# Will this change to a Trainium2 kernel pass its check?

The kernel runs 3 model parts in a row (aimv2, helium, llama1b) on the 8 cores of one Trainium2 chip. It is written with Tile and Bass and kept as a source tree under src/, which a build step joins into one file. The check builds it, runs it in the instruction-level simulator with the race detector on, and compares the outputs with a reference. The source before the change passes.

## The change

~~~diff
--- a/src/aimv2/attend.py
+++ b/src/aimv2/attend.py
@@ -1,3 +1,4 @@
+from src.aimv2 import config
 from src.common import consts, evac, pe, softmax
 def scores(nc, A, L, R, i):
     for part in (("a_kT", 0), ("a_kT", 1), ("a_qT", i // 2)):
@@ -30,6 +31,7 @@
     out = A.f32(bank)[:, (i % 2) * 128:(i % 2) * 128 + 128]
     return L.pe.up(pe.group(nc, out, ((A["a_v"][:, j, :], A["a_pT"][:, j, tok]) for j in range(4))))
 def hand_over(nc, A, L, R, h, bank, at):
-    out = A["a_mixT"][:, :].rearrange("p (s i t) -> p i s t", s=8, i=4)[:, 2 * h:2 * h + 2, :, :]
-    evac.leave(nc, A, L, R, "dve", bank, at, out, A.f32(bank)[:, 0:256].rearrange("p (i s t) -> p i s t", i=2, s=8))
+    for c in range(2):
+        out = A["a_mixT"][:, :].rearrange("p (s j t) -> p j s t", s=8, j=4)[:, config.BLOCKS.index(2 * h + c), :, :]
+        evac.leave(nc, A, L, R, "dve", bank, at, out, A.f32(bank)[:, c * 128:c * 128 + 128].rearrange("p (s t) -> p s t", s=8))
 
--- a/src/aimv2/close.py
+++ b/src/aimv2/close.py
@@ -17,9 +17,9 @@
     n = output.factor(nc, A, L, R, A[f"a_sq{h}"], A[f"a_rs{h}"][:, :], at, 1024, config.NEXT_EPS)
     L.act.hold(nc.vector, n)
     L.dve.hold(nc.vector, L.dve.n)
-    t, w = 16 - 16 * h, 16 + 16 * h
-    L.dve.up(nc.vector.tensor_tensor(out=A[f"a_u{h}"][:, :, :], in0=A[f"a_y{h}"][:, :, t:t + w],
-                                     in1=A[f"a_rs{h}"][:, t:t + w].unsqueeze(1).to_broadcast((128, 8, w)), op=ALU.mult))
+    w = 32 - 16 * h
+    L.dve.up(nc.vector.tensor_tensor(out=A[f"a_u{h}"][:, :, :], in0=A[f"a_y{h}"][:, :, 0:w],
+                                     in1=A[f"a_rs{h}"][:, 0:w].unsqueeze(1).to_broadcast((128, 8, w)), op=ALU.mult))
     L.dve.last(A[f"a_u{h}"])
 def rows(nc, A, L, R, h):
     n = {}
--- a/src/aimv2/config.py
+++ b/src/aimv2/config.py
@@ -2,6 +2,7 @@
 EPS = 1e-5
 NEXT_EPS = 1e-6
 SCALE = 0.088388348
+BLOCKS = (1, 2, 3, 0)
 F_CHUNKS = ((0, 128), (128, 128), (256, 96))
 TENSORS = [
     ("a_x", (128, 4, 1024), BF), ("a_xr", (64, 1024), BF), ("a_g2", (128, 2, 8), BF), ("a_g", (128, 2, 8), F32),
@@ -19,7 +20,7 @@
         (f"a_hm{_h}", (128, 8, 32), BF), (f"a_hmT{_h}", (128, 8, 8, 32), BF),
         (f"a_sil{_h}", (128, 3, 256), BF), (f"a_hid{_h}", (128, 3, 256), BF),
         (f"a_y{_h}", (128, 8, 32), BF), (f"a_sq{_h}", (128, 8, 32), BF), (f"a_rs{_h}", (128, 32), F32),
-        (f"a_u{_h}", (128, 8, 16 + 16 * _h), BF), (f"a_uT{_h}", (128, 8, 8, 16 + 16 * _h), BF), (f"a_rows{_h}", (32, 2, 1024), BF),
+        (f"a_u{_h}", (128, 8, 32 - 16 * _h), BF), (f"a_uT{_h}", (128, 8, 8, 32 - 16 * _h), BF), (f"a_rows{_h}", (32, 2, 1024), BF),
     ]
     for _p in range(2):
         TENSORS += [(f"a_yp{_h}{_p}", (128, 8, 4, 32), BF), (f"a_rp{_h}{_p}", (128, 8, 4, 32), BF)]
--- a/src/aimv2/loads.py
+++ b/src/aimv2/loads.py
@@ -1,4 +1,5 @@
 from concourse import bass
+from src.aimv2 import config
 from src.common import consts
 def interleaved(w):
     return w[:, :].rearrange("(p k) m -> p k m", k=8)
@@ -16,8 +17,8 @@
            part=A["a_wo"][:, 4 * g:4 * g + 4, :], key=("a_wo", g))
 def second(nc, A, W, ins, pid):
     x = ins["aimv2_x"]
-    for i in range(4):
-        W.load("a_xr", x[bass.ds(pid * 16 + 128 * i, 16), :], part=A["a_xr"][i * 16:(i + 1) * 16, :], key=("a_xr", i))
+    for j, block in enumerate(config.BLOCKS):
+        W.load("a_xr", x[bass.ds(pid * 16 + 128 * block, 16), :], part=A["a_xr"][j * 16:(j + 1) * 16, :], key=("a_xr", j))
 def third(nc, A, W, ins, table):
     W.load("a_wg", interleaved(ins["aimv2_w_gate"]))
     W.load("a_wu", interleaved(ins["aimv2_w_up"]))
--- a/src/aimv2/stages.py
+++ b/src/aimv2/stages.py
@@ -99,15 +99,12 @@
     with K.section(f"aimv2_rows{h}") as (nc, A, L, W, R):
         closing.rows(nc, A, L, R, h)
         L.ends(A, pe=f"a_y{h} consts")
-    if h == 0:
-        K.X.move(K.A["h_x20"][:, 0, :], K.A["a_rows0"][16:32, :, :].rearrange("t c n -> t (c n)"), rearrange="R t (S n) -> S (R t) n",
-                 sizes=dict(S=8))
-    else:
-        K.X.move(K.A["h_x21"][:, :, :], K.A["a_rows1"][:, :, :].rearrange("t c n -> t (c n)"),
-                 rearrange="R (i t) (S n) -> S (R t) i n", sizes=dict(i=2, t=16, S=8))
+    blocks = 2 - h
+    K.X.move(K.A[f"h_x2{h}"][:, :, :], K.A[f"a_rows{h}"][0:16 * blocks, :, :].rearrange("t c n -> t (c n)"),
+             rearrange="R (i t) (S n) -> S (R t) i n", sizes=dict(i=blocks, t=16, S=8))
 def result(K, h):
-    y0, rows = K.A["a_y0A"], K.A[f"a_rows{h}"]
+    y0, rows, blocks = K.A["a_y0A"], K.A[f"a_rows{h}"], config.BLOCKS[2 * h:2 * h + 2]
     def pairs(r):
-        return [(y0[16 * r:16 * r + 16, 2 * h + i, :], rows[16 * i:16 * i + 16, 0, :]) for i in range(2)]
-    K.X.to_first(y0[:, 2 * h:2 * h + 2, :], pairs)
+        return [(y0[16 * r:16 * r + 16, block, :], rows[16 * j:16 * j + 16, 0, :]) for j, block in enumerate(blocks)]
+    K.X.to_first([y0[:, block, :] for block in blocks], pairs)
 
--- a/src/common/exchange.py
+++ b/src/common/exchange.py
@@ -34,7 +34,7 @@
                 self.handle.remote_dma(dst, src, remote_sem=arrived, local_sem=read, pid=to.peer_pid,
                                        routing_id=to.peer_routing_id, dma_engine_mask=to.peer_dma_mask)
             if rank == 0:
-                self.handle.wait_inc(arrived, total, acquire=[out])
+                self.handle.wait_inc(arrived, total, acquire=out)
         sent.append(pairs)
     def close(self):
         self.settle("last")
--- a/src/helium/config.py
+++ b/src/helium/config.py
@@ -6,7 +6,7 @@
     ("h_fq", (128, 8, 256), BF), ("h_fk", (128, 8, 128), BF), ("h_fv", (128, 8, 128), BF),
     ("h_cs", (128, 2, 3, 64), BF), ("h_cs2", (128, 2, 3, 64, 2), BF), ("h_csT", (128, 2, 384), BF),
     ("h_qb", (128, 4, 384), BF), ("h_t2", (128, 3, 384), BF), ("h_qr", (128, 3, 384), BF),
-    ("h_v", (128, 3, 128), BF), ("h_x20", (128, 1, 256), BF), ("h_x21", (128, 2, 256), BF),
+    ("h_v", (128, 3, 128), BF), ("h_x20", (128, 2, 256), BF), ("h_x21", (128, 1, 256), BF),
     ("h_scout", (128, 2, 16), BF), ("h_scoutA", (128, 8, 2, 16), BF), ("h_x3", (128, 2, 16), BF), ("h_x3A", (128, 8, 2, 16), BF),
 ]
 for _i in range(3):
--- a/src/helium/output.py
+++ b/src/helium/output.py
@@ -11,11 +11,11 @@
     L.dve.last(A["h_x3"])
     L.pe.last(A["h_wo"], A["h_scoutA"], A["h_x20"], A["consts"])
 def block(nc, A, L, R, i):
-    bank, x2 = R.take(nc.tensor), A["h_x21" if i else "h_x20"]
+    bank, x2 = R.take(nc.tensor), A[f"h_x2{i // 2}"]
     out = A.f32(bank)[:, 0:256]
     n = L.pe.up(pe.group(nc, out, ((A[f"h_mixA{i}"][:, j // 2, j % 2, :], A["h_wo"][:, j, :]) for j in range(16))))
     L.pe.hold(nc.vector, n)
-    L.dve.up(nc.vector.tensor_tensor(out=A[f"h_y1{i}"][:, :], in0=out, in1=x2[:, max(i - 1, 0), :], op=ALU.add))
+    L.dve.up(nc.vector.tensor_tensor(out=A[f"h_y1{i}"][:, :], in0=out, in1=x2[:, i % 2, :], op=ALU.add))
     R.free(bank, L.dve)
     L.dve.last(A[f"h_y1{i}"], x2)
     L.pe.last(A["h_wo"], A[f"h_mixA{i}"])
--- a/src/helium/qkv.py
+++ b/src/helium/qkv.py
@@ -1,20 +1,14 @@
 from src.common import consts, evac, pe
 HEADS = (("h_fk", 0), ("h_fq", 0), ("h_fq", 128), ("h_fv", 0))
-def pair(nc, A, L, R, part, first, on):
-    w, u = 128 * (1 + part), A[f"a_uT{part}"]
+def pair(nc, A, L, R, i, first, on):
+    u, t, tok = A[f"a_uT{i // 2}"], 16 * (i % 2), slice(i * 128, (i + 1) * 128)
     bank = R.take(nc.tensor)
+    psum = A.f32(bank)[:, 0:256].rearrange("p (c t) -> p c t", c=2)
     for c in range(2):
         name, at = HEADS[first + c]
-        out = A.f32(bank)[:, c * w:(c + 1) * w].rearrange("p (r t) -> p r t", r=8)
-        last = pe.group(nc, out, ((A[name][:, k, at:at + 128], u[:, :, k, :]) for k in range(8)))
-    n = L.pe.up(last)
-    for c in range(2):
-        dst = A["h_qb"][:, first + c, 128 * part:128 * part + w]
-        src = A.f32(bank)[:, c * w:(c + 1) * w]
-        evac.leave(nc, A, L, R, on, bank, n, dst.rearrange("p (i r t) -> p r i t", r=8, t=16),
-                   src.rearrange("p (r i t) -> p r i t", r=8, t=16))
-def values(nc, A, L, R, part):
-    blocks = (0,) if part == 0 else (1, 2)
-    evac.turned(nc, A, L, R, "act", [A["h_qb"][:, 3, i * 128:(i + 1) * 128] for i in blocks], consts.get(A, "ident"),
-                128, 128, A["h_v"][:, blocks[0]:blocks[-1] + 1, :], "p (i e) -> p i e", e=128)
+        last = pe.group(nc, psum[:, c, :].rearrange("p (r t) -> p r t", r=8),
+                        ((A[name][:, k, at:at + 128], u[:, :, k, t:t + 16]) for k in range(8)))
+    evac.leave(nc, A, L, R, on, bank, L.pe.up(last), A["h_qb"][:, first:first + 2, tok], psum)
+def values(nc, A, L, R, i):
+    evac.turned(nc, A, L, R, "act", [A["h_qb"][:, 3, i * 128:(i + 1) * 128]], consts.get(A, "ident"), 128, 128, A["h_v"][:, i, :])
 
--- a/src/helium/rope.py
+++ b/src/helium/rope.py
@@ -1,22 +1,17 @@
 from concourse import mybir
 from src.common import consts
 ALU = mybir.AluOpType
-def turn(nc, A, L, R, part):
-    w = 128 * (1 + part)
-    tok = slice(128 * part, 128 * part + w)
+def turn(nc, A, L, R, i):
+    tok = slice(i * 128, (i + 1) * 128)
     qb, t2, qr = (A[n][:, 0:3, tok] for n in ("h_qb", "h_t2", "h_qr"))
-    cos, sin = A["h_csT"][:, 0, tok], A["h_csT"][:, 1, tok]
-    groups = ((0, 3),) if part == 0 else ((0, 2), (2, 3))
-    banks = []
-    for a, b in groups:
-        bank = R.take(nc.tensor)
-        out = A.f32(bank)[:, 0:(b - a) * w].rearrange("p (h t) -> p h t", h=b - a)
-        banks.append((a, b, out, bank, L.pe.up(nc.tensor.matmul(out, consts.get(A, "swap"), qb[:, a:b, :], start=True, stop=True))))
-    L.dve.up(nc.vector.tensor_tensor(out=qr, in0=qb, in1=cos.unsqueeze(1).to_broadcast((128, 3, w)), op=ALU.mult))
-    for a, b, out, bank, n in banks:
-        L.pe.hold(nc.vector, n)
-        n = L.dve.up(nc.vector.tensor_tensor(out=t2[:, a:b, :], in0=out, in1=sin.unsqueeze(1).to_broadcast((128, b - a, w)), op=ALU.mult))
-        R.free(bank, L.dve)
+    cos, sin = (A["h_csT"][:, c, tok].unsqueeze(1).to_broadcast((128, 3, 128)) for c in range(2))
+    bank = R.take(nc.tensor)
+    psum = A.f32(bank)[:, 0:384].rearrange("p (h t) -> p h t", h=3)
+    n = L.pe.up(nc.tensor.matmul(psum, consts.get(A, "swap"), qb, start=True, stop=True))
+    L.dve.up(nc.vector.tensor_tensor(out=qr, in0=qb, in1=cos, op=ALU.mult))
+    L.pe.hold(nc.vector, n)
+    n = L.dve.up(nc.vector.tensor_tensor(out=t2, in0=psum, in1=sin, op=ALU.mult))
+    R.free(bank, L.dve)
     L.dve.hold(nc.vector, n)
     L.dve.up(nc.vector.tensor_tensor(out=qr, in0=qr, in1=t2, op=ALU.add))
 
--- a/src/helium/stages.py
+++ b/src/helium/stages.py
@@ -1,15 +1,15 @@
 from src.helium import attend as attention
 from src.helium import output as projection
 from src.helium import qkv, rope
-def project(K, p):
-    with K.section(f"helium_qkv{p}") as (nc, A, L, W, R):
+def project(K, i):
+    with K.section(f"helium_qkv{i}") as (nc, A, L, W, R):
         for first in (0, 2):
-            qkv.pair(nc, A, L, R, p, first, "dve" if first else "act")
-        L.ends(A, pe=f"a_uT{p} h_fq h_fk h_fv", act="h_qb", dve="h_qb")
-def turn(K, p):
-    with K.section(f"helium_rope{p}") as (nc, A, L, W, R):
-        rope.turn(nc, A, L, R, p)
-        qkv.values(nc, A, L, R, p)
+            qkv.pair(nc, A, L, R, i, first, "dve" if first else "act")
+        L.ends(A, pe=f"a_uT{i // 2} h_fq h_fk h_fv", act="h_qb", dve="h_qb")
+def turn(K, i):
+    with K.section(f"helium_rope{i}") as (nc, A, L, W, R):
+        rope.turn(nc, A, L, R, i)
+        qkv.values(nc, A, L, R, i)
         L.ends(A, pe="h_qb consts", act="h_v", dve="h_qb h_t2 h_qr h_csT")
 def scores(K, i):
     with K.section(f"helium_scores{i}") as (nc, A, L, W, R):
@@ -29,8 +29,6 @@
         L.ends(A, pe=f"h_v h_pT{i}")
     if i == 0:
         K.X.move(K.A["h_scoutA"][:, :, :, :], K.A["h_scout"][:, :, :], repeat="R p h t -> S p R h t")
-    else:
-        send(K, i)
 def send(K, i):
     K.X.move(K.A[f"h_mixA{i}"][:, :, :, :], K.A[f"h_mix{i}"][:, :, :], repeat="R p h t -> S p R h t")
 def scout(K):
@@ -41,5 +39,5 @@
     with K.section(f"helium_output{i}") as (nc, A, L, W, R):
         projection.block(nc, A, L, R, i)
     y1 = K.A[f"h_y1A{i}"]
-    K.X.to_first(y1[:, :, :], lambda r: [(y1[:, r, :], K.A[f"h_y1{i}"][:, :])])
+    K.X.to_first([y1[:, :, :]], lambda r: [(y1[:, r, :], K.A[f"h_y1{i}"][:, :])])
 
--- a/src/llama1b/stages.py
+++ b/src/llama1b/stages.py
@@ -51,7 +51,7 @@
 def output(K):
     with K.section("llama1b_output") as (nc, A, L, W, R):
         projection.parts(nc, A, L, R)
-    K.X.to_first(K.A["l_rp"][:, :], lambda r: [(K.A["l_rp"][16 * r:16 * r + 16, :], K.A["l_yp"][:, :])])
+    K.X.to_first([K.A["l_rp"][:, :]], lambda r: [(K.A["l_rp"][16 * r:16 * r + 16, :], K.A["l_yp"][:, :])])
 def total(K):
     with K.section("llama1b_total") as (nc, A, L, W, R):
         projection.total(nc, A, L, R, projection.residual(nc, A, L, R))
--- a/src/schedule.py
+++ b/src/schedule.py
@@ -28,43 +28,46 @@
         helium.turn_weights(K, 0)
         helium.mix(K, 0)
         aimv2.close(K)
+        helium.project(K, 1)
+        helium.turn(K, 1)
         aimv2.rows(K, 1)
+        helium.scores(K, 1)
+        helium.divide(K, 1)
+        helium.turn_weights(K, 1)
+        helium.mix(K, 1)
         llama.pairs(K, "K")
         helium.scout(K)
         helium.send(K, 0)
+        helium.send(K, 1)
         aimv2.result(K, 0)
         aimv2.result(K, 1)
         llama.keys(K, range(8))
         K.warm(3)
-        helium.project(K, 1)
+        helium.project(K, 2)
         K.warm(3)
         llama.merge(K)
         llama.gain(K)
-        helium.turn(K, 1)
+        helium.turn(K, 2)
         K.warm(4)
         llama.project(K)
-        K.warm(2)
+        helium.output(K, 0)
         llama.place(K)
-        for i in (1, 2):
-            helium.scores(K, i)
+        helium.scores(K, 2)
         llama.scores(K)
-        helium.divide(K, 1)
-        helium.turn_weights(K, 1)
+        helium.divide(K, 2)
+        helium.turn_weights(K, 2)
         llama.exponents(K)
-        helium.divide(K, 2)
         llama.pairs(K, "V", (0,))
+        helium.mix(K, 2)
+        helium.send(K, 2)
         llama.divide(K)
-        helium.mix(K, 1)
-        helium.turn_weights(K, 2)
         llama.turn_weights(K)
         llama.pairs(K, "V", (1,))
-        helium.mix(K, 2)
         llama.mix(K)
-        helium.output(K, 0)
+        helium.output(K, 1)
         store(K, outs[0][:, :].rearrange("(i p) n -> p i n", p=128), K.A["a_y0A"][:, :, :])
         store_block(K, outs, 0)
         llama.output(K)
-        helium.output(K, 1)
         helium.output(K, 2)
         store_block(K, outs, 1)
         llama.total(K)
~~~

## Review

The change reorders four token blocks, splits helium sections and reorders the schedule. In src/schedule.py, the file whose order the change alters most, what is the complete stage order before the change, including the lines the diff does not print?

~~~text
$ cat -n src/schedule.py | sed -n '1,77p'
1	from src.aimv2 import config as a_config
2	from src.aimv2 import stages as aimv2
3	from src.common import consts, kit
4	from src.helium import config as h_config
5	from src.helium import stages as helium
6	from src.llama1b import config as l_config
7	from src.llama1b import stages as llama
8	def run(tc, ins, outs):
9	    K = kit.Kit(tc, ins, (consts.TENSORS, a_config.TENSORS, h_config.TENSORS, l_config.TENSORS),
10	                a_config.RECEIVED + h_config.RECEIVED + l_config.RECEIVED)
11	    with K.exchanges():
12	        aimv2.attention(K)
13	        llama.constants(K)
14	        aimv2.output(K)
15	        aimv2.first_up(K)
16	        aimv2.down(K, 0, 0)
17	        aimv2.down(K, 0, 1)
18	        aimv2.second_up(K)
19	        aimv2.last_loads(K)
20	        aimv2.down(K, 1, 0)
21	        aimv2.down(K, 1, 1)
22	        K.warm(12)
23	        helium.project(K, 0)
24	        helium.turn(K, 0)
25	        helium.scores(K, 0)
26	        helium.divide(K, 0)
27	        aimv2.rows(K, 0)
28	        helium.turn_weights(K, 0)
29	        helium.mix(K, 0)
30	        aimv2.close(K)
31	        aimv2.rows(K, 1)
32	        llama.pairs(K, "K")
33	        helium.scout(K)
34	        helium.send(K, 0)
35	        aimv2.result(K, 0)
36	        aimv2.result(K, 1)
37	        llama.keys(K, range(8))
38	        K.warm(3)
39	        helium.project(K, 1)
40	        K.warm(3)
41	        llama.merge(K)
42	        llama.gain(K)
43	        helium.turn(K, 1)
44	        K.warm(4)
45	        llama.project(K)
46	        K.warm(2)
47	        llama.place(K)
48	        for i in (1, 2):
49	            helium.scores(K, i)
50	        llama.scores(K)
51	        helium.divide(K, 1)
52	        helium.turn_weights(K, 1)
53	        llama.exponents(K)
54	        helium.divide(K, 2)
55	        llama.pairs(K, "V", (0,))
56	        llama.divide(K)
57	        helium.mix(K, 1)
58	        helium.turn_weights(K, 2)
59	        llama.turn_weights(K)
60	        llama.pairs(K, "V", (1,))
61	        helium.mix(K, 2)
62	        llama.mix(K)
63	        helium.output(K, 0)
64	        store(K, outs[0][:, :].rearrange("(i p) n -> p i n", p=128), K.A["a_y0A"][:, :, :])
65	        store_block(K, outs, 0)
66	        llama.output(K)
67	        helium.output(K, 1)
68	        helium.output(K, 2)
69	        store_block(K, outs, 1)
70	        llama.total(K)
71	        store_block(K, outs, 2)
72	        store(K, outs[2][:, :], K.A["l_y2"][:, :])
73	def store(K, out, src):
74	    with K.tc.If(K.pid == 0):
75	        K.nc.sync.dma_start(out=out, in_=src)
76	def store_block(K, outs, i):
77	    store(K, outs[1][i * 128:(i + 1) * 128, :], K.A[f"h_y1A{i}"][:, :, :].rearrange("p r n -> p (r n)"))
~~~

The schedule showed the old helium order at lines 23 to 69, and its run builds kit.Kit as K. What do section, warm and exchanges do in src/common/kit.py?

~~~text
$ cat -n src/common/kit.py | sed -n '1,28p'
1	from contextlib import contextmanager
2	from concourse.mybir import EngineType as E
3	from src.common import arena, consts, exchange, lanes, pe, ring, stream
4	class Kit:
5	    def __init__(self, tc, ins, tables, received):
6	        self.tc, self.nc, self.ins, self.received = tc, tc.nc, ins, received
7	        self.A = arena.Arena(self.nc)
8	        self.A.plan(*tables)
9	        self.table = self.nc.inline_tensor(consts.table(), "consts")
10	        self.L = lanes.Lanes(tc, 12)
11	        self.W, self.R = stream.Stream(self.nc, self.A, self.L), ring.Ring(self.A, range(7))
12	        self.X, self.pid, self.held = None, None, None
13	    @contextmanager
14	    def exchanges(self):
15	        ordered = {E.PE, E.DVE, E.Pool, E.SP}
16	        self.nc.gpsimd.memset(self.A["l_rp"][:, :], 0.0)
17	        with self.tc.manual_schedule(engines=ordered), exchange.opened(self.tc, [self.A[n][:] for n in self.received], 28) as self.X:
18	            yield
19	    def warm(self, count):
20	        with self.section("warm") as (nc, A, L, W, R):
21	            pe.warm(nc, A, L, count)
22	    @contextmanager
23	    def section(self, name):
24	        with self.L.section(name):
25	            self.W.open()
26	            self.R.open()
27	            self.A.ready.clear()
28	            yield self.nc, self.A, self.L, self.W, self.R
~~~

kit.py imports arena and builds arena.Arena, likely the place where tensors get memory. How are SBUF tensors placed, and do live ranges let two tensors share bytes?

~~~text
$ cat -n src/common/arena.py | sed -n '1,35p'
1	from src.common import layout
2	from src.common.dtypes import BF, F32
3	BASE = 16512
4	def width(shape, dtype):
5	    n = 2 if dtype == BF else 4
6	    for s in shape[1:]:
7	        n *= s
8	    return (n + 31) // 32 * 32
9	class Arena:
10	    def __init__(self, nc):
11	        self.nc, self.end, self.t, self.ready = nc, BASE, {}, {}
12	        self.banks = [nc.alloc_psum_tensor(f"bank{i}", (128, 512), F32) for i in range(8)]
13	    def place(self, name, shape, dtype=BF):
14	        t = self.nc.alloc_sbuf_tensor_at(name, tuple(shape), dtype, offset=self.end)
15	        self.end += width(shape, dtype)
16	        self.t[name] = t
17	        return t
18	    def plan(self, *tables):
19	        todo = {name: (shape, dtype) for table in tables for name, shape, dtype in table}
20	        for generations in layout.REGIONS:
21	            start = top = self.end
22	            for names in generations:
23	                self.end = start
24	                for name in names:
25	                    self.place(name, *todo.pop(name))
26	                top = max(top, self.end)
27	            self.end = top
28	        for name, (shape, dtype) in todo.items():
29	            self.place(name, shape, dtype)
30	    def __getitem__(self, name):
31	        return self.t[name]
32	    def f32(self, b):
33	        return self.banks[b][:, :]
34	    def bf16(self, b):
35	        return self.banks[b][:, :].bitcast(BF)
~~~

kit.py line 11 also builds ring.Ring, likely the PSUM bank ring. What do take and free do?

~~~text
$ cat -n src/common/ring.py | sed -n '1,21p'
1	class Ring:
2	    def __init__(self, A, banks):
3	        self.A, self.banks, self.at, self.credit, self.kept = A, banks, 0, {}, set()
4	    def open(self):
5	        self.credit = {}
6	    def take(self, engine):
7	        while self.banks[self.at % len(self.banks)] in self.kept:
8	            self.at += 1
9	        bank = self.banks[self.at % len(self.banks)]
10	        self.at += 1
11	        if bank in self.credit:
12	            lane, n = self.credit.pop(bank)
13	            lane.hold(engine, n)
14	        return bank
15	    def keep(self, bank):
16	        self.kept.add(bank)
17	        return bank
18	    def free(self, bank, lane):
19	        self.kept.discard(bank)
20	        self.credit[bank] = (lane, lane.n)
21	        lane.last(self.A.banks[bank])
~~~

The ring showed that take waits on the last credit of a bank inside one section. The arena places generations at one common start, so tensors share bytes. Which tensors does layout.REGIONS overlay?

~~~text
$ cat -n src/common/layout.py | sed -n '1,11p'
1	REGIONS = (
2	    (("a_x", "a_hs", "a_hT", "a_wq", "a_wk", "a_wv", "a_qT", "a_kT", "a_v", "a_mixT"),
3	     ("a_sil0", "a_sil1", "a_hid0", "a_hid1", "l_K2", "l_V", "l_w")),
4	    (("a_p",), ("a_yp00", "a_yp01"), ("a_rows0",)),
5	    (("a_pT",), ("a_yp10", "a_yp11"), ("a_rows1",)),
6	    (("a_wo",), ("l_KT", "l_wo")),
7	    (("h_wq", "h_wk", "h_wv"),
8	     ("h_qb", "h_t2", "h_qr", "h_p0", "h_p1", "h_p2", "l_wk", "l_pT", "l_dg", "l_vx", "l_M", "l_kn", "l_a", "l_b")),
9	    (("l_K",), ("h_pT1", "h_pT2", "l_p")),
10	    (("a_wg", "a_wu", "a_wd"), ("l_V20", "l_V21", "l_yp", "l_qk", "l_v"), ("l_y2",)),
11	)
~~~

Line 9 of layout.py overlays h_pT1, h_pT2 and l_p on l_K. The changed order writes h_pT1 in turn_weights 1 ahead of llama.pairs K, which was ahead of it before. What do llama.pairs and its neighbours call?

~~~text
$ cat -n src/llama1b/stages.py | sed -n '1,57p'
1	from src.llama1b import cache, loads
2	from src.llama1b import mix as mixing
3	from src.llama1b import output as projection
4	from src.llama1b import project as projections
5	from src.llama1b import rope
6	from src.llama1b import scores as scoring
7	def constants(K):
8	    with K.section("llama1b_constants") as (nc, A, L, W, R):
9	        cache.constants(nc, A, L)
10	def pairs(K, which, halves=(0, 1)):
11	    with K.section("llama1b_pairs") as (nc, A, L, W, R):
12	        for c in halves:
13	            cache.pairs(nc, A, L, W, which, c)
14	def keys(K, which):
15	    with K.section("llama1b_keys") as (nc, A, L, W, R):
16	        for a in which:
17	            cache.turn(nc, A, L, R, a)
18	def merge(K):
19	    with K.section("llama1b_merge") as (nc, A, L, W, R):
20	        cache.angles(nc, A, L, W)
21	        for which in ("k", "v"):
22	            cache.merge(nc, A, L, W, which)
23	def gain(K):
24	    with K.section("llama1b_gain") as (nc, A, L, W, R):
25	        projections.gain(nc, A, L)
26	        L.dve.hold(nc.sync, 1)
27	        W.depth = 12
28	        loads.cache(nc, A, W, K.ins, "V")
29	        loads.output(nc, A, W, K.ins)
30	def project(K):
31	    with K.section("llama1b_project") as (nc, A, L, W, R):
32	        rope.turn(nc, A, L, R, *projections.run(nc, A, L, R))
33	def place(K):
34	    with K.section("llama1b_place") as (nc, A, L, W, R):
35	        rope.place(nc, A, L, R)
36	def scores(K):
37	    with K.section("llama1b_scores") as (nc, A, L, W, R):
38	        K.held = scoring.run(nc, A, L, R)
39	def exponents(K):
40	    with K.section("llama1b_exponents") as (nc, A, L, W, R):
41	        scoring.exponents(nc, A, L, R, *K.held)
42	def divide(K):
43	    with K.section("llama1b_divide") as (nc, A, L, W, R):
44	        scoring.divide(nc, A, L)
45	def turn_weights(K):
46	    with K.section("llama1b_turn") as (nc, A, L, W, R):
47	        mixing.turn(nc, A, L, R)
48	def mix(K):
49	    with K.section("llama1b_mix") as (nc, A, L, W, R):
50	        mixing.run(nc, A, L, R)
51	def output(K):
52	    with K.section("llama1b_output") as (nc, A, L, W, R):
53	        projection.parts(nc, A, L, R)
54	    K.X.to_first(K.A["l_rp"][:, :], lambda r: [(K.A["l_rp"][16 * r:16 * r + 16, :], K.A["l_yp"][:, :])])
55	def total(K):
56	    with K.section("llama1b_total") as (nc, A, L, W, R):
57	        projection.total(nc, A, L, R, projection.residual(nc, A, L, R))
~~~

The section llama1b_pairs calls cache.pairs, and llama.stages line 38 stores a result in K.held across sections, which may keep PSUM banks. In src/llama1b/cache.py, which tile does pairs K read and which does it write?

~~~text
$ cat -n src/llama1b/cache.py | sed -n '1,26p'
1	from src.common import consts, evac
2	def constants(nc, A, L):
3	    L.pool.up(nc.gpsimd.memset(A["l_Q"][:, :], 0.0))
4	    L.pool.up(nc.gpsimd.memset(A["l_ones"][:, :], 1.0))
5	    L.pool.last(A["l_Q"], A["l_ones"])
6	def angles(nc, A, L, W):
7	    W.hold(nc.gpsimd, ("l_cs", 0), ("l_cs", 1))
8	    for c in range(2):
9	        L.pool.up(nc.gpsimd.tensor_copy(out=A["l_cos"][:, c, :], in_=A["l_cs"][:, 0, :]))
10	        L.pool.up(nc.gpsimd.tensor_scalar_mul(A["l_sin"][:, c, :], A["l_cs"][:, 1, :], 1.0 if c else -1.0))
11	    L.pool.last(A["l_cs"], A["l_cos"], A["l_sin"])
12	def merge(nc, A, L, W, which):
13	    W.hold(nc.vector, "l_w" + which)
14	    at = 256 if which == "k" else 320
15	    L.dve.up(nc.vector.tensor_copy(out=A["l_w"][:, :, at:at + 64], in_=A["l_w" + which][:, :, :]))
16	    L.dve.last(A["l_w"], A["l_w" + which])
17	def pairs(nc, A, L, W, which, c):
18	    W.hold(nc.vector, ("l_" + which, 2 * c), ("l_" + which, 2 * c + 1))
19	    out = A["l_K2"][:, 4 * c:4 * c + 4, :, :, :] if which == "K" else A[f"l_V2{c}"][:, :, :, :, :]
20	    src = A["l_" + which][:, 8 * c:8 * c + 8, :, :].rearrange("p (a two) j e -> p a two j e", two=2)
21	    L.dve.up(nc.vector.tensor_copy(out=out.rearrange("p a j two e -> p a two j e"), in_=src))
22	    L.dve.last(A["l_" + which], A["l_K2" if which == "K" else f"l_V2{c}"])
23	def turn(nc, A, L, R, a):
24	    evac.turned(nc, A, L, R, "act", [A["l_K2"][:, a, j, :, :].rearrange("p two e -> p (two e)") for j in range(4)],
25	                consts.get(A, "ident"), 128, 128, A["l_KT"][:, a, :])
26	    L.ends(A, pe="l_K2 consts", act="l_KT")
~~~

Lines 17 to 22 of cache.py show that pairs K has the vector engine read l_K and write l_K2. Over the whole of src/, which lines name l_K, h_pT or l_p, with the shapes that decide which bytes meet?

~~~text
$ grep -rnE 'h_pT|"l_K"|"l_p"|"l_" \+|l_K2|h_p\{|"h_p[0-9]"' src
src/common/layout.py:3:     ("a_sil0", "a_sil1", "a_hid0", "a_hid1", "l_K2", "l_V", "l_w")),
src/common/layout.py:8:     ("h_qb", "h_t2", "h_qr", "h_p0", "h_p1", "h_p2", "l_wk", "l_pT", "l_dg", "l_vx", "l_M", "l_kn", "l_a", "l_b")),
src/common/layout.py:9:    (("l_K",), ("h_pT1", "h_pT2", "l_p")),
src/llama1b/mix.py:3:    evac.turned(nc, A, L, R, "act", [A["l_p"][:, j * 128:(j + 1) * 128] for j in range(4)], consts.get(A, "ident", 64)[:, 0:64],
src/llama1b/config.py:8:    ("l_K", (128, 16, 4, 64), BF), ("l_V", (128, 16, 4, 64), BF), ("l_K2", (128, 8, 4, 2, 64), BF), ("l_V20", (128, 4, 4, 2, 64), BF),
src/llama1b/config.py:13:    ("l_vx", (64, 2, 64), BF), ("l_stat", (64, 8), F32), ("l_p", (64, 512), BF), ("l_pT", (128, 4, 64), BF),
src/llama1b/cache.py:18:    W.hold(nc.vector, ("l_" + which, 2 * c), ("l_" + which, 2 * c + 1))
src/llama1b/cache.py:19:    out = A["l_K2"][:, 4 * c:4 * c + 4, :, :, :] if which == "K" else A[f"l_V2{c}"][:, :, :, :, :]
src/llama1b/cache.py:20:    src = A["l_" + which][:, 8 * c:8 * c + 8, :, :].rearrange("p (a two) j e -> p a two j e", two=2)
src/llama1b/cache.py:22:    L.dve.last(A["l_" + which], A["l_K2" if which == "K" else f"l_V2{c}"])
src/llama1b/cache.py:24:    evac.turned(nc, A, L, R, "act", [A["l_K2"][:, a, j, :, :].rearrange("p two e -> p (two e)") for j in range(4)],
src/llama1b/cache.py:26:    L.ends(A, pe="l_K2 consts", act="l_KT")
src/llama1b/scores.py:14:    st, p, s, sn = A["l_stat"], A["l_p"], A.f32(old)[0:64, :], A.f32(new)[0:64, 0:1]
src/llama1b/scores.py:27:    st, p, one = A["l_stat"], A["l_p"], consts.get(A, "ident", 64)[:, 0:64]
src/llama1b/loads.py:9:        W.load("l_" + which, src[:, part, :, :], part=A["l_" + which][:, part, :, :], key=("l_" + which, c))
src/helium/stages.py:17:        L.ends(A, pe="h_qr consts", act=f"h_p{i} h_stat{i}", dve=f"h_stat{i}")
src/helium/stages.py:21:        L.ends(A, dve=f"h_p{i} h_stat{i}")
src/helium/stages.py:25:        L.ends(A, pe=f"h_p{i} consts", act=f"h_pT{i}", dve=f"h_pT{i}" if i == 2 else "")
src/helium/stages.py:29:        L.ends(A, pe=f"h_v h_pT{i}")
src/helium/config.py:14:    TENSORS += [(f"h_stat{_i}", (128, 3, 2), F32), (f"h_p{_i}", (128, 2, _n), BF), (f"h_pT{_i}", (128, _i + 1, 2, 128), BF),
src/helium/attend.py:18:        softmax.exponents(nc, L, s, A[f"h_p{i}"][:, h, :], st[:, 0, h:h + 1], st[:, 1, h:h + 1], m)
src/helium/attend.py:24:        softmax.weigh(nc, L, A[f"h_p{i}"][:, h, :], st[:, 2, h:h + 1])
src/helium/attend.py:26:    m, out = 2 * (i + 1), A[f"h_pT{i}"][:, :, :, :].rearrange("p j h t -> p (j h t)")
src/helium/attend.py:29:        evac.turned(nc, A, L, R, "dve" if a else "act", [A[f"h_p{i}"][:, c % 2, (c // 2) * 128:(c // 2) * 128 + 128] for c in blocks],
src/helium/attend.py:34:    n = L.pe.up(pe.group(nc, out, ((A["h_v"][:, j, :], A[f"h_pT{i}"][:, j, :, :]) for j in range(i + 1))))
~~~

helium/config.py line 14 gives h_pT1 128 by 2 by 2 by 128 in BF, 1024 bytes per partition, at the start of l_K, whose parts take 4*64*2 = 512 bytes, so l_K parts 0 and 1 are hit. How does helium's attend write h_pT1, and on which engines?

~~~text
$ cat -n src/helium/attend.py | sed -n '1,40p'
1	from src.common import consts, evac, pe, softmax
2	def scores(nc, A, L, R, i):
3	    n, tok, out = (i + 1) * 128, slice(i * 128, (i + 1) * 128), []
4	    for h in range(2):
5	        bank = R.take(nc.tensor)
6	        s = A.f32(bank)
7	        nc.tensor.matmul(s[:, 0:n], A["h_qr"][:, 1 + h, tok], A["h_qr"][:, 0, 0:n], start=True, stop=False)
8	        last = nc.tensor.matmul(s[:, tok], consts.get(A, "ident"), consts.get(A, "mask"), start=False, stop=True)
9	        out.append((bank, L.pe.up(last)))
10	    return out
11	def exponents(nc, A, L, R, i, banks):
12	    n, st = (i + 1) * 128, A[f"h_stat{i}"]
13	    for h, (bank, at) in enumerate(banks):
14	        s = A.f32(bank)[:, 0:n]
15	        L.pe.hold(nc.vector, at)
16	        m = softmax.peak(nc, L, s, st[:, 0, h:h + 1])
17	        L.dve.last(A.banks[bank])
18	        softmax.exponents(nc, L, s, A[f"h_p{i}"][:, h, :], st[:, 0, h:h + 1], st[:, 1, h:h + 1], m)
19	        R.free(bank, L.act)
20	def divide(nc, A, L, i):
21	    st = A[f"h_stat{i}"]
22	    softmax.inverse(nc, L, st[:, 1, :], st[:, 2, :])
23	    for h in range(2):
24	        softmax.weigh(nc, L, A[f"h_p{i}"][:, h, :], st[:, 2, h:h + 1])
25	def turn(nc, A, L, R, i):
26	    m, out = 2 * (i + 1), A[f"h_pT{i}"][:, :, :, :].rearrange("p j h t -> p (j h t)")
27	    for a in range(0, m, 4):
28	        blocks = range(a, min(a + 4, m))
29	        evac.turned(nc, A, L, R, "dve" if a else "act", [A[f"h_p{i}"][:, c % 2, (c // 2) * 128:(c // 2) * 128 + 128] for c in blocks],
30	                    consts.get(A, "ident"), 128, 128, out[:, a * 128:blocks[-1] * 128 + 128])
31	def mix(nc, A, L, R, i, scout):
32	    bank = R.take(nc.tensor)
33	    out = A.f32(bank)[:, 0:256].rearrange("p (h t) -> p h t", h=2)
34	    n = L.pe.up(pe.group(nc, out, ((A["h_v"][:, j, :], A[f"h_pT{i}"][:, j, :, :]) for j in range(i + 1))))
35	    if scout:
36	        L.pe.hold(nc.vector, n)
37	        L.dve.up(nc.vector.tensor_copy(out=A["h_scout"][:, :, :], in_=out[:, :, 1:32:2]))
38	        L.dve.last(A["h_scout"])
39	    lane, _ = evac.leave(nc, A, L, R, "dve" if scout else "act", bank, n, A[f"h_mix{i}"][:, :, :], out)
40	    lane.last(A[f"h_mix{i}"])
~~~

Attend lines 25 to 30 show one ACT copy writing all 512 columns of h_pT1 for block 1. W.hold in cache.pairs (line 18) is given the vector engine and the keys of the l_K load, ahead of the read of l_K. What do load and hold in src/common/stream.py do across sections?

~~~text
$ cat -n src/common/stream.py | sed -n '1,27p'
1	class Stream:
2	    def __init__(self, nc, A, lanes):
3	        self.nc, self.A, self.lanes = nc, A, lanes
4	        self.at, self.ticket, self.past, self.sent, self.depth = 0, {}, set(), [], len(lanes.loads)
5	    def open(self):
6	        self.past |= set(self.ticket)
7	        self.ticket, self.sent = {}, []
8	    def load(self, name, src, part=None, key=None, queue=None):
9	        engine = queue or self.nc.sync
10	        lane = self.lanes.loads[self.at % len(self.lanes.loads)]
11	        self.at += 1
12	        if lane.n:
13	            lane.hold(engine, lane.n)
14	        if len(self.sent) >= self.depth:
15	            before, n = self.sent[-self.depth]
16	            before.hold(engine, n)
17	        dst = self.A[name][:] if part is None else part
18	        lane.up(engine.dma_start(out=dst, in_=src), 16)
19	        self.sent.append((lane, lane.n))
20	        self.ticket[key or name] = (lane, lane.n)
21	        lane.last(self.A[name])
22	    def hold(self, engine, *keys):
23	        for key in keys:
24	            assert key in self.ticket or key in self.past, key
25	            if key in self.ticket:
26	                lane, n = self.ticket[key]
27	                lane.hold(engine, n)
~~~

Stream lines 22 to 27 show that hold issues a wait for a load of the open section and none for one of an earlier section, where Tile's own ordering is left. In llama1b/stages.py, gain issues the V half of the cache load. Over the whole of src/, does any line after turn_weights 1 load l_K again, and where else is pairs called?

~~~text
$ grep -rnE 'loads\.cache|cache\.pairs|llama\.pairs|def cache|l_raw|settle\(' src
src/aimv2/stages.py:34:        l_loads.cache(nc, A, W, K.ins, "K")
src/aimv2/stages.py:85:    K.X.settle("mix")
src/aimv2/stages.py:98:    K.X.settle(f"parts{h}")
src/schedule.py:32:        llama.pairs(K, "K")
src/schedule.py:55:        llama.pairs(K, "V", (0,))
src/schedule.py:60:        llama.pairs(K, "V", (1,))
src/common/exchange.py:23:    def settle(self, group):
src/common/exchange.py:40:        self.settle("last")
src/llama1b/stages.py:13:            cache.pairs(nc, A, L, W, which, c)
src/llama1b/stages.py:28:        loads.cache(nc, A, W, K.ins, "V")
src/llama1b/loads.py:5:def cache(nc, A, W, ins, which):
~~~

Over src/, the K load is issued at aimv2/stages.py line 34 alone. The banks held across llama.scores and llama.exponents are still open. How does llama1b/scores.py keep and free them?

~~~text
$ cat -n src/llama1b/scores.py | sed -n '1,33p'
1	from concourse import mybir
2	from src.common import consts, pe, softmax
3	from src.llama1b import config
4	ALU = mybir.AluOpType
5	ACT = mybir.ActivationFunctionType
6	def run(nc, A, L, R):
7	    new, old = R.keep(R.take(nc.tensor)), R.keep(R.take(nc.tensor))
8	    q = [A["l_Q"][:, a * 64:a * 64 + 64] for a in range(8)]
9	    pe.group(nc, A.f32(new)[0:64, 0:1], ((q[a], A["l_kn"][:, a:a + 1]) for a in range(8)))
10	    L.pe.up(pe.group(nc, A.f32(old)[0:64, :], ((q[a], A["l_KT"][:, a, :]) for a in range(8))))
11	    L.pe.last(A["l_Q"], A["l_kn"], A["l_KT"], A.banks[new], A.banks[old])
12	    return new, old
13	def exponents(nc, A, L, R, new, old):
14	    st, p, s, sn = A["l_stat"], A["l_p"], A.f32(old)[0:64, :], A.f32(new)[0:64, 0:1]
15	    softmax.peak(nc, L, s, st[:, 0:1], negate=False)
16	    L.dve.up(nc.vector.tensor_copy(out=st[:, 1:2], in_=sn))
17	    R.free(new, L.dve)
18	    L.dve.last(A.banks[old])
19	    L.dve.hold(nc.vector, L.dve.n)
20	    n = L.dve.up(nc.vector.tensor_scalar(out=st[:, 2:3], in0=st[:, 0:1], scalar1=st[:, 1:2], scalar2=-config.SCALE,
21	                                         op0=ALU.max, op1=ALU.mult))
22	    softmax.exponents(nc, L, s, p[:, :], st[:, 2:3], st[:, 3:4], n, config.SCALE)
23	    R.free(old, L.act)
24	    L.act.up(nc.scalar.activation(out=st[:, 4:5], in_=st[:, 1:2], func=ACT.Exp, bias=st[:, 2:3], scale=config.SCALE))
25	    L.ends(A, act="l_p l_stat", dve="l_stat")
26	def divide(nc, A, L):
27	    st, p, one = A["l_stat"], A["l_p"], consts.get(A, "ident", 64)[:, 0:64]
28	    L.dve.hold(nc.vector, L.dve.up(nc.vector.tensor_tensor(out=st[:, 5:6], in0=st[:, 3:4], in1=st[:, 4:5], op=ALU.add)))
29	    softmax.inverse(nc, L, st[:, 5:6], st[:, 6:7])
30	    softmax.weigh(nc, L, p[:, :], st[:, 6:7])
31	    L.dve.last(p)
32	    L.dve.up(nc.vector.tensor_scalar(out=A["l_dg"][:, :], in0=one, scalar1=st[:, 4:5], scalar2=st[:, 6:7], op0=ALU.mult, op1=ALU.mult))
33	    L.ends(A, dve="l_stat l_dg consts")
~~~

Lines 7, 17 and 23 show the two banks kept until exponents frees them, and take skips kept banks, so the reordered sections between cannot get them. The question for the check is whether the read of l_K in pairs K fails, and under which name.

## Verdict

1. The change reorders aimv2 blocks, splits helium qkv and rope by block, and moves helium block 1 ahead of llama.pairs K.
2. Main hazard: layout.py line 9 starts h_pT1 where l_K starts. h_pT1 takes 2*2*128*2 = 1024 bytes per partition (helium/config.py 14). An l_K part takes 4*64*2 = 512 (llama1b/config.py 8), so parts 0 and 1 are hit.
3. Before: pairs K (schedule.py 32) copied l_K to l_K2 before turn_weights 1 (line 52).
4. Now: turn_weights 1 comes first. Its ACT copy fills all of h_pT1 (helium/attend.py 25 to 30); pairs c=0 then reads l_K parts 0 to 7 (cache.py 20, 21). l_K is loaded once, at aimv2/stages.py 34; stream.py 22 to 27 waits for no load of an earlier section.
5. The read follows the write and gets softmax weights for keys.
6. Held llama banks: closed by ring.py 7 and scores.py 7, 17, 23. to_first: acquire= now takes the list that the caller passes, in place of [out].
7. Open: rows, close and norm code were not read; the simulator's rule for foreign bytes. A wrong-values result would have the same cause; a bad read is likelier.

Forecast: bad read.

## The check

~~~text
tile_stack_aimv2_helium_llama1b.py: 43 modules, 1361 lines
E   concourse.bass_interp.WorkerFailure: Worker process crashed during simulation: 1 (exit code 1), 2 (exit code 1), 3 (exit code 1), 4 (exit code 1), 5 (exit code 1), 6 (exit code 1), 7 (exit code 1), 8 (exit code 1)
E   Worker 1 raised RuntimeError: Attempt to read data for sbuf tensor timed_kernel/l_K_139 (id: 51) accessed memory that's potentially conflicting with
E     - timed_kernel/h_pT1_140 (debug: Some(OpDebugInfo(OpDebugInfoData { op_name: None, tensorizer_id: None, filename: Some("tile_stack_aimv2_helium_llama1b.py"), lineno: Some(679), bass_funcname: Some("common_arena__Arena.place"), kernel_name: Some("test_tile_stack_aimv2_helium_llama1b:timed_kernel"), 
E    [len(self.mem_ids) = 143]
E   caused by RuntimeError: in instruction I-1641: OpDebugInfo(OpDebugInfoData { op_name: None, tensorizer_id: None, filename: Some("tile_stack_aimv2_helium_llama1b.py"), lineno: Some(1045), bass_funcname: Some("llama1b_cache__pairs"), kernel_name: Some("test_tile_stack_aimv2_helium_llama1b:timed_kernel"), 
E   (The other workers' errors are in this exception's `raised`, and on stderr.)
1 failed
~~~

## Finding the cause

The check named the l_K read in llama1b_cache__pairs against h_pT1 bytes, which answers the last question: the read fails as a bad read. Does output.scout, in the changed helium/output.py, still fit the two-block h_x20?

~~~text
$ cat -n src/helium/output.py | sed -n '1,21p'
1	from concourse import mybir
2	from src.common import consts, evac, pe
3	ALU = mybir.AluOpType
4	def scout(nc, A, L, R):
5	    bank = R.take(nc.tensor)
6	    out = A.f32(bank)[:, 0:32]
7	    for n in range(2):
8	        pairs = [(A["h_wo"][:, j, n::2], A["h_scoutA"][:, j // 2, j % 2, :]) for j in range(16)]
9	        last = pe.group(nc, out[:, n * 16:(n + 1) * 16], [(A["h_x20"][0:32, 0, n::2], consts.get(A, "odd", 32))] + pairs)
10	    evac.leave(nc, A, L, R, "dve", bank, L.pe.up(last), A["h_x3"][:, :, :], out.rearrange("p (n t) -> p n t", n=2))
11	    L.dve.last(A["h_x3"])
12	    L.pe.last(A["h_wo"], A["h_scoutA"], A["h_x20"], A["consts"])
13	def block(nc, A, L, R, i):
14	    bank, x2 = R.take(nc.tensor), A[f"h_x2{i // 2}"]
15	    out = A.f32(bank)[:, 0:256]
16	    n = L.pe.up(pe.group(nc, out, ((A[f"h_mixA{i}"][:, j // 2, j % 2, :], A["h_wo"][:, j, :]) for j in range(16))))
17	    L.pe.hold(nc.vector, n)
18	    L.dve.up(nc.vector.tensor_tensor(out=A[f"h_y1{i}"][:, :], in0=out, in1=x2[:, i % 2, :], op=ALU.add))
19	    R.free(bank, L.dve)
20	    L.dve.last(A[f"h_y1{i}"], x2)
21	    L.pe.last(A["h_wo"], A[f"h_mixA{i}"])
~~~

Line 9 of helium/output.py reads block 0 of h_x20 on 32 partitions, which the two-block shape still offers. What is the exact changed order in schedule.py around turn_weights 1 and llama.pairs K, for the place where the pairs section can stand?

~~~text
$ cat -n src/schedule.py | sed -n '20,62p'
20	        aimv2.down(K, 1, 0)
21	        aimv2.down(K, 1, 1)
22	        K.warm(12)
23	        helium.project(K, 0)
24	        helium.turn(K, 0)
25	        helium.scores(K, 0)
26	        helium.divide(K, 0)
27	        aimv2.rows(K, 0)
28	        helium.turn_weights(K, 0)
29	        helium.mix(K, 0)
30	        aimv2.close(K)
31	        helium.project(K, 1)
32	        helium.turn(K, 1)
33	        aimv2.rows(K, 1)
34	        helium.scores(K, 1)
35	        helium.divide(K, 1)
36	        helium.turn_weights(K, 1)
37	        helium.mix(K, 1)
38	        llama.pairs(K, "K")
39	        helium.scout(K)
40	        helium.send(K, 0)
41	        helium.send(K, 1)
42	        aimv2.result(K, 0)
43	        aimv2.result(K, 1)
44	        llama.keys(K, range(8))
45	        K.warm(3)
46	        helium.project(K, 2)
47	        K.warm(3)
48	        llama.merge(K)
49	        llama.gain(K)
50	        helium.turn(K, 2)
51	        K.warm(4)
52	        llama.project(K)
53	        helium.output(K, 0)
54	        llama.place(K)
55	        helium.scores(K, 2)
56	        llama.scores(K)
57	        helium.divide(K, 2)
58	        helium.turn_weights(K, 2)
59	        llama.exponents(K)
60	        llama.pairs(K, "V", (0,))
61	        helium.mix(K, 2)
62	        helium.send(K, 2)
~~~

The place for the pairs section depends on when its output bytes are free. Which engines does closing.rows use in the changed src/aimv2/close.py?

~~~text
$ cat -n src/aimv2/close.py | sed -n '1,37p'
1	from concourse import mybir
2	from src.aimv2 import config, output
3	from src.common import consts, evac, pe
4	ALU = mybir.AluOpType
5	ACT = mybir.ActivationFunctionType
6	def reduce(nc, A, L, R, h, p):
7	    bank, ks, part = R.take(nc.tensor), slice(4 * p, 4 * p + 4), A[f"a_rp{h}{p}"]
8	    out = A.f32(bank)[:, 0:128].rearrange("p (k t) -> p k t", k=4)
9	    n = L.pe.up(pe.group(nc, out, ((consts.get(A, "ident"), part[:, r, :, :]) for r in range(8))))
10	    L.pe.hold(nc.vector, n)
11	    y = A[f"a_y{h}"][:, ks, :]
12	    n = L.dve.up(nc.vector.tensor_tensor(out=y, in0=out, in1=A["a_x1"][:, ks, 32 * h:32 * h + 32], op=ALU.add))
13	    R.free(bank, L.dve)
14	    L.dve.hold(nc.scalar, n)
15	    return L.act.up(nc.scalar.activation(out=A[f"a_sq{h}"][:, ks, :], in_=y, func=ACT.Square))
16	def norm(nc, A, L, R, h, at):
17	    n = output.factor(nc, A, L, R, A[f"a_sq{h}"], A[f"a_rs{h}"][:, :], at, 1024, config.NEXT_EPS)
18	    L.act.hold(nc.vector, n)
19	    L.dve.hold(nc.vector, L.dve.n)
20	    w = 32 - 16 * h
21	    L.dve.up(nc.vector.tensor_tensor(out=A[f"a_u{h}"][:, :, :], in0=A[f"a_y{h}"][:, :, 0:w],
22	                                     in1=A[f"a_rs{h}"][:, 0:w].unsqueeze(1).to_broadcast((128, 8, w)), op=ALU.mult))
23	    L.dve.last(A[f"a_u{h}"])
24	def rows(nc, A, L, R, h):
25	    n = {}
26	    for c in range(2):
27	        bank = R.take(nc.tensor)
28	        for k in range(8):
29	            last = nc.tensor.matmul(A.f32(bank)[0:32, k::8], A[f"a_y{h}"][:, k, :], consts.get(A, "ident")[:, c * 64:(c + 1) * 64],
30	                                    start=True, stop=True)
31	        n[c] = bank, L.pe.up(last)
32	    for c, (bank, at) in n.items():
33	        evac.leave(nc, A, L, R, "dve" if c else "act", bank, at, A[f"a_rows{h}"][:, 0, c * 512:(c + 1) * 512], A.f32(bank)[0:32, :])
34	    L.act.hold(nc.vector, L.act.n)
35	    L.dve.hold(nc.vector, L.dve.n)
36	    L.dve.up(nc.vector.tensor_copy(out=A[f"a_rows{h}"][:, 1, :], in_=A[f"a_rows{h}"][:, 0, :]))
37	    L.ends(A, act=f"a_rows{h}", dve=f"a_rows{h}")
~~~

Lines 36 to 38 of schedule.py put turn_weights 1 and mix 1 ahead of llama.pairs K, and the close.py lines show the row work on PE, ACT and DVE. This run is to find out whether the l_K copy ahead of turn_weights 1 cures the read.

The message names a read of l_K in llama1b_cache__pairs that meets bytes of h_pT1. layout.py line 9 places h_pT1 and l_K at the same start, so l_K has to be copied to l_K2 before h_pT1 is written. The change moved helium.turn_weights(K, 1) to schedule.py line 36, while llama.pairs(K, "K") stayed behind it at line 38. Its ACT copy (helium/attend.py lines 25 to 30) fills 1024 bytes per partition, which are l_K parts 0 and 1. The DVE copy of cache.py lines 20 and 21 with c=0 then reads parts 0 to 7. Line 36 of the changed schedule set it off.

~~~diff
--- a/src/schedule.py
+++ b/src/schedule.py
@@ -33,9 +33,9 @@
         aimv2.rows(K, 1)
         helium.scores(K, 1)
         helium.divide(K, 1)
+        llama.pairs(K, "K")
         helium.turn_weights(K, 1)
         helium.mix(K, 1)
-        llama.pairs(K, "K")
         helium.scout(K)
         helium.send(K, 0)
         helium.send(K, 1)
~~~

The copy of l_K to l_K2 precedes the h_pT1 write, and Tile makes the ACT copy wait for the DVE read, since the two tensors are aliases. The bad read should go away, and the kernel likely passes with helium block 1 still early.

~~~text
tile_stack_aimv2_helium_llama1b.py: 43 modules, 1361 lines
Relative error of output 0 in the simulator: 3.955e-03
Relative error of output 1 in the simulator: 6.541e-03
Relative error of output 2 in the simulator: 7.869e-03
1 passed
~~~

The fix was run again with one part left out at a time (lines of the changed kernel):
- src/schedule.py:36: needed; without it: E   concourse.bass_interp.WorkerFailure: Worker process crashed during simulation: 1 (exit code 1), 2 (exit code 1), 3 (exit code 1)
- src/schedule.py:38: needed; without it: E   concourse.bass_interp.WorkerFailure: Worker process crashed during simulation: 1 (exit code 1), 2 (exit code 1), 3 (exit code 1), 4 (exit code 1), 5 (exit code 1), 6 (exit code 1), 7 (exit code 1)

## Why

Line 9 of src/common/layout.py starts h_pT1 on the same bytes as l_K. The changed src/schedule.py has helium.turn_weights(K, 1) at line 36 and llama.pairs(K, "K") at line 38. The ACT copy set up in src/helium/attend.py fills h_pT1, 1024 bytes per partition, which are entries 0 and 1 of l_K's second axis; the DVE copy in src/llama1b/cache.py with c=0 reads entries 0 to 7. The check stopped in llama1b_cache__pairs, at a read of l_K that met bytes of h_pT1. Moving only the pairs section, ahead of turn_weights 1 and mix 1, gave a passing run; of these two, turn_weights 1 writes h_pT1 and mix 1 reads it.

To carry away: with h_pT1 placed on l_K, copying l_K to l_K2 ahead of the h_pT1 write held before the change and in the fix, and copying it behind that write failed.

Read before the verdict: src/schedule.py:1-77, src/common/kit.py:1-28, src/common/arena.py:1-35, src/common/ring.py:1-21, src/common/layout.py:1-11, src/llama1b/stages.py:1-57, src/llama1b/cache.py:1-26, src/helium/attend.py:1-40, src/common/stream.py:1-27, src/llama1b/scores.py:1-33.
